# Will this change to a Trainium2 kernel pass its check?

The kernel runs 3 model parts in a row (glmedge, zamba, falcon3) on the 8 cores of one Trainium2 chip. It is written with Tile and Bass and kept as a source tree under src/, which a build step joins into one file. The check builds it, runs it in the instruction-level simulator with the race detector on, and compares the outputs with a reference. The source before the change passes.

## The change

~~~diff
--- a/src/glmedge/plan.py
+++ b/src/glmedge/plan.py
@@ -12,6 +12,7 @@
 V, K_T, Q_T = Place("temp_b", 3840, 256, TILES), Place("temp_b", 4608), Place("temp_b", 5376, 512, 2)
 PROBS, PROBS_T, MIXED = Place("temp_b", 6400, 1536, 2), Place("temp_b", 9472, 1536, 2), Place("temp_b", 12544, 512, TILES)
 SILU, HID, HID_T = Place("temp_a", 0, 768, 2), Place("temp_a", 1536, 768, 2), Place("temp_a", 3072, 1536, 2)
+AT_ONCE = 10
 class Glmedge:
     def __init__(self, k):
         self.k, self.w = k, k.of(NAME)
@@ -54,7 +55,10 @@
         k, w = self.k, self.w
         for tile, piece in self.wo.loads(w["w_o"]):
             k.stream.load(tile, piece)
-        for tile, piece in in_turn(self.gate.loads(w["w_gate"]), self.up.loads(w["w_up"])):
-            k.stream.load(tile, piece, run=2 * HIDDEN)
+        for n, (tile, piece) in enumerate(in_turn(self.gate.loads(w["w_gate"]), self.up.loads(w["w_up"]))):
+            if n < AT_ONCE:
+                k.stream.load(tile, piece, run=2 * HIDDEN)
+            else:
+                k.stream.add("gate and up", tile, piece, run=2 * HIDDEN)
         self.down.add("down", w["w_down"])
 
--- a/src/schedule.py
+++ b/src/schedule.py
@@ -44,6 +44,7 @@
     loom = k.loom
     first, second = Side(mlp.factor(k, g, 0)), Side(mlp.factor(k, g, 1))
     loom.until(lambda: first.done, first, last)
+    k.stream.need("gate and up")
     loom.weave(mlp.gate_up(k, g, 0, (0, 1)), second, last)
     k.read_rank()
     z.load_weights()
@@ -69,6 +70,7 @@
         yield wait
         if i in g.turned:
             break
+    yield 6000 if i else 2000
     yield from inproj.factors(k, z, i)
     yield 1000
     yield from end
@@ -98,13 +100,14 @@
         loom.weave(inproj.project_steps_and_states(k, z, i), *filter(None, [before]), *rest)
         first = Side(chain.decays_and_links(k, z, i))
         k.stream.need("values")
-        loom.weave(inproj.project_values(k, z, i), *filter(None, [before]), first, *rest)
+        loom.weave(inproj.project_values(k, z, i, (0, 1)), *filter(None, [before]), first, *rest)
         if before:
             loom.until(lambda: before.done, before, first, *rest)
             k.stream.need("out")
             loom.weave(out.project_out(k, z, i - 1), first, *rest)
             ends.append(Side(first_output() if i == 1 else zamba_finish.finish(k, z, i - 1, g.x2[i - 1])))
             rest = sides + ends
+        loom.weave(inproj.project_values(k, z, i, (2, 3)), first, *rest)
         before = Side(chain.values_and_mix(k, z, i))
         k.stream.need("gate")
         loom.weave(inproj.project_gate(k, z, i), first, before, *rest)
--- a/src/zamba/finish.py
+++ b/src/zamba/finish.py
@@ -1,12 +1,12 @@
 from src.common.exchange import sums
 from src.common.norms import rstd_of_parts
 from src.common.residual import X3, add_parts
-from src.common.types import ALU, BF16, OWN, P, TILES
+from src.common.types import ALU, BF16, OWN, P
 from src.zamba.config import ALL_CHANNELS, EPS
 def finish(k, z, i, x2):
     nc = k.nc
     yield k.exchange.left(("a", i))
-    total = yield from add_parts(k, k.exchange.a[i][:], on_pe=i == TILES - 1)
+    total = yield from add_parts(k, k.exchange.a[i][:], on_pe=i != 1)
     factor = z.stat(3)
     rstd_of_parts(k, factor[:], sums(k.exchange.a[i][:]), ALL_CHANNELS, EPS)
     x3 = z.x3[i] = k.arena.tile(X3, [P, OWN], BF16, "x3", i)
--- a/src/zamba/inproj.py
+++ b/src/zamba/inproj.py
@@ -33,15 +33,16 @@
         k.stream.mark = nc.tensor.matmul(bank[:, :P], z.wbc[:, n, :], k.exchange.operand(i, n), start=n == 0, stop=n == KT - 1)
         yield P
     to_tokens(k, z, i, z.row[i], slice(TILES_U - 1, TILES_U))
-def project_values(k, z, i):
+def project_values(k, z, i, tiles):
     bank = z.u_bank[i][0]
-    for m in range(TILES_U - 1):
+    for m in tiles:
         for n in range(KT):
             w = z.wval[n, m * P : m * P + P]
             to = bank[:, m * P : m * P + P]
             k.stream.mark = k.nc.tensor.matmul(to, w, k.exchange.operand(i, n), start=n == 0, stop=n == KT - 1)
             yield P
-    to_tokens(k, z, i, z.row[i], slice(0, TILES_U - 1))
+    if m == TILES_U - 2:
+        to_tokens(k, z, i, z.row[i], slice(0, TILES_U - 1))
 def project_gate(k, z, i):
     bank, _ = k.arena.pair("z")
     for n in range(KT):
~~~

## Review

The change touches the stream of weights, the schedule, the finish and the in-projection. This first look lists the files of the source tree. Which files hold the stream, the arena and the loom?

~~~text
$ wc -l src/*
    1 src/NAME
  206 src/build.py
   59 src/common/arena.py
   31 src/common/consts.py
   39 src/common/exchange.py
   25 src/common/kernel.py
   10 src/common/norms.py
   29 src/common/residual.py
   29 src/common/root.py
   11 src/common/softmax.py
    7 src/common/spec.py
   56 src/common/stream.py
   18 src/common/tables.py
    4 src/common/transposes.py
   12 src/common/types.py
   49 src/common/vectors.py
   33 src/common/weave.py
   34 src/falcon3/chain.py
   10 src/falcon3/config.py
   19 src/falcon3/finish.py
   27 src/falcon3/handover.py
   23 src/falcon3/keys.py
   38 src/falcon3/mix.py
   20 src/falcon3/out.py
   59 src/falcon3/plan.py
   25 src/falcon3/qkv.py
   36 src/falcon3/rope.py
   29 src/falcon3/scores.py
   36 src/glmedge/attention.py
   11 src/glmedge/config.py
   16 src/glmedge/finish.py
   47 src/glmedge/mlp.py
   59 src/glmedge/plan.py
   29 src/glmedge/prologue.py
   15 src/glmedge/qkv.py
   29 src/glmedge/rope.py
   18 src/glmedge/wo.py
   18 src/main.py
  123 src/schedule.py
   24 src/zamba/chain.py
   11 src/zamba/config.py
   19 src/zamba/conv.py
   31 src/zamba/decay.py
   17 src/zamba/finish.py
   52 src/zamba/inproj.py
   13 src/zamba/link.py
   37 src/zamba/mix.py
   27 src/zamba/out.py
   78 src/zamba/plan.py
 1649 total
~~~

The list shows src/common/stream.py, src/common/arena.py and src/common/weave.py as the likely holders of stream, arena and loom. How do load, add and need of the stream order the weight loads, and on which queue?

~~~text
$ cat -n src/common/stream.py | sed -n '1,56p'
1	from collections import deque
2	from concourse import mybir
3	from src.common.arena import Place
4	from src.common.types import BF16, P
5	DEPTH, RUN = 16, 2048
6	RATE = 220.0
7	BEHIND = mybir.DependencyInfo(mybir.DependencyClass.Sync, mybir.DependencyReason.DATA)
8	class Stream:
9	    def __init__(self, k):
10	        self.k, self.turn, self.queue = k, 0, deque()
11	        self.ring = [k.tc.alloc_semaphore(f"stream_{n}") for n in range(DEPTH)]
12	        self.mark = None
13	    def load(self, tile, *pieces, run=RUN):
14	        sem = self.ring[self.turn % DEPTH]
15	        self.turn += 1
16	        with self.k.tc.tile_critical(name=f"load_{self.turn}", done={(sem, 16 * len(pieces)): [tile]}) as section:
17	            for dst, src in pieces:
18	                self.k.nc.sync.dma_start(dst, src, max_dma_last_dim=run).then_inc(sem, 16)
19	        return section
20	    def add(self, label, tile, *pieces, run=RUN):
21	        self.queue.append((label, tile, pieces, run))
22	    def _next(self):
23	        _, tile, pieces, run = self.queue.popleft()
24	        section = self.load(tile, *pieces, run=run)
25	        if self.mark:
26	            self.k.tc.add_manual_dep(section, self.mark.ins.name, BEHIND, reason="the stream follows PE")
27	        return sum(dst.nbytes() for dst, _ in pieces)
28	    def flow(self):
29	        while True:
30	            yield self._next() / RATE if self.queue else 500
31	    def need(self, label):
32	        while any(one[0] == label for one in self.queue):
33	            self._next()
34	class Weight:
35	    VIEWS = {"tile": "(n p) c -> p n c", "run": "(p n) c -> p n c", "pair": "(r p j) c -> p r j c"}
36	    def __init__(self, k, place, name, rows, columns, each, order="tile"):
37	        self.k, self.each, self.order, self.tiles = k, each, order, []
38	        for first in range(0, rows // P, each):
39	            at = Place(place.region, place.offset + first * columns * 2)
40	            self.tiles.append(k.arena.tile(at, [P, each, columns], BF16, f"{name}_{first}"))
41	    def loads(self, source):
42	        pairs = self.order == "pair"
43	        view = source.rearrange(self.VIEWS[self.order], p=P, **({"j": 2} if pairs else {}))
44	        step = self.each // 2 if pairs else self.each
45	        for i, tile in enumerate(self.tiles):
46	            to = tile[:].rearrange("p (r j) c -> p r j c", j=2) if pairs else tile[:]
47	            yield tile, (to, view[:, i * step : i * step + step])
48	    def add(self, label, source):
49	        for tile, piece in self.loads(source):
50	            self.k.stream.add(label, tile, piece)
51	    def __getitem__(self, at):
52	        n, columns = at if isinstance(at, tuple) else (at, slice(None))
53	        return self.tiles[n // self.each][:, n % self.each, columns]
54	def in_turn(*each):
55	    for loads in zip(*each):
56	        yield from loads
~~~

stream.py lines 13-33 show that a load starts a nc.sync DMA with a semaphore from a ring, and that need pops the queue in order until no entry with the label remains. Where does schedule.py call need and the plans, and in which order?

~~~text
$ cat -n src/schedule.py | sed -n '1,80p'
1	from concourse import mybir
2	from src.common.weave import Side, drain
3	from src.falcon3 import chain as falcon3_chain, keys, rope as falcon3_rope
4	from src.falcon3.plan import Falcon3
5	from src.glmedge import attention, finish as glmedge_finish, mlp, prologue, qkv, wo
6	from src.glmedge.plan import Glmedge
7	from src.zamba import chain, finish as zamba_finish, inproj, out
8	from src.zamba.plan import Zamba
9	ENGINES = {getattr(mybir.EngineType, name) for name in ("PE", "Activation", "DVE", "Pool", "SP")}
10	def loads(k, g, z, f):
11	    g.load_first()
12	    g.load_rest()
13	    for layer in (g, z, f):
14	        layer.load_vectors()
15	def attention_part(k, g):
16	    loom, due = k.loom, k.exchange.due
17	    loom.weave(prologue.first_norm(k, g, 0))
18	    attend = []
19	    for i in range(3):
20	        norm = Side(prologue.first_norm(k, g, i + 1) if i < 2 else iter(()))
21	        loom.weave(qkv.project(k, g, i), norm, *attend)
22	        drain(norm)
23	        if i == 0:
24	            g.load_own()
25	            k.vectors.load()
26	        attend.append(Side(attention.attend(k, g, i)))
27	    loom.until(lambda: attend[1].done, *attend)
28	    loom.reach(due["a", 0], *attend)
29	    k.vectors.turn()
30	    loom.weave(wo.attention_out(k, g, 0), attend[2])
31	    norm = Side(wo.second_norm(k, g, 0))
32	    loom.until(lambda: norm.done, norm, attend[2])
33	    loom.reach(due["a", 1], attend[2])
34	    loom.weave(wo.attention_out(k, g, 1), attend[2])
35	    norm = Side(wo.second_norm(k, g, 1))
36	    loom.until(lambda: norm.done and attend[2].done, norm, attend[2])
37	    def last_tile():
38	        yield k.exchange.left(("a", 2))
39	        yield from wo.attention_out(k, g, 2, side=True)
40	        yield from wo.second_norm(k, g, 2)
41	        yield from mlp.factor(k, g, 2)
42	    return Side(last_tile())
43	def mlp_part(k, g, z, f, last):
44	    loom = k.loom
45	    first, second = Side(mlp.factor(k, g, 0)), Side(mlp.factor(k, g, 1))
46	    loom.until(lambda: first.done, first, last)
47	    loom.weave(mlp.gate_up(k, g, 0, (0, 1)), second, last)
48	    k.read_rank()
49	    z.load_weights()
50	    loom.until(lambda: last.done and second.done, second, last)
51	    z.make_constants()
52	    f.make_constants()
53	    sides, keys_0 = [], Side(keys.turn_keys(k, f, 0), 8000)
54	    for i in range(3):
55	        if i < 2:
56	            loom.weave(mlp.gate_up(k, g, i + 1, (0,)), keys_0, *sides)
57	        k.stream.need("down")
58	        loom.weave(mlp.turn_hidden(k, g, i, 0))
59	        loom.weave(mlp.turn_hidden(k, g, i, 1))
60	        loom.weave(mlp.down(k, g, i), *sides)
61	        sides.append(Side(finished(k, g, z, i), 3000 if i < 2 else 0))
62	        if i < 2:
63	            loom.weave(mlp.gate_up(k, g, i + 1, (1,)), keys_0, *sides)
64	    drain(keys_0)
65	    return sides
66	def finished(k, g, z, i):
67	    end = glmedge_finish.finish(k, g, i)
68	    for wait in end:
69	        yield wait
70	        if i in g.turned:
71	            break
72	    yield from inproj.factors(k, z, i)
73	    yield 1000
74	    yield from end
75	def zamba_part(k, g, z, f, sides):
76	    loom = k.loom
77	    z.start()
78	    turned = Side(keys.turn_keys(k, f, 1))
79	    ends, before = [turned], None
80	    def first_output():
~~~

schedule.py lines 41-65 show where the change inserts its need, between loom.until and gate_up; they drain down at line 57. What does the rest of zamba_part do with before, rest, ends and the stream labels?

~~~text
$ cat -n src/schedule.py | sed -n '75,123p'
75	def zamba_part(k, g, z, f, sides):
76	    loom = k.loom
77	    z.start()
78	    turned = Side(keys.turn_keys(k, f, 1))
79	    ends, before = [turned], None
80	    def first_output():
81	        end = zamba_finish.finish(k, z, 0, g.x2[0])
82	        for wait in end:
83	            if 0 in z.x3:
84	                break
85	            yield wait
86	        yield 3000
87	        while not turned.done:
88	            yield 500
89	        decode = falcon3_chain.decode(k, f, z.x3[0])
90	        yield next(decode)
91	        yield next(decode)
92	        yield from end
93	        yield from decode
94	    for i in range(3):
95	        loom.until(lambda: i in z.row, *sides, *ends)
96	        rest = sides + ends
97	        k.stream.need("states")
98	        loom.weave(inproj.project_steps_and_states(k, z, i), *filter(None, [before]), *rest)
99	        first = Side(chain.decays_and_links(k, z, i))
100	        k.stream.need("values")
101	        loom.weave(inproj.project_values(k, z, i), *filter(None, [before]), first, *rest)
102	        if before:
103	            loom.until(lambda: before.done, before, first, *rest)
104	            k.stream.need("out")
105	            loom.weave(out.project_out(k, z, i - 1), first, *rest)
106	            ends.append(Side(first_output() if i == 1 else zamba_finish.finish(k, z, i - 1, g.x2[i - 1])))
107	            rest = sides + ends
108	        before = Side(chain.values_and_mix(k, z, i))
109	        k.stream.need("gate")
110	        loom.weave(inproj.project_gate(k, z, i), first, before, *rest)
111	        loom.until(lambda: first.done, first, before, *rest)
112	    loom.until(lambda: before.done, before, *ends)
113	    loom.weave(out.project_out(k, z, 2), *ends)
114	    ends.append(Side(zamba_finish.finish(k, z, 2, g.x2[2])))
115	    loom.until(lambda: all(side.done for side in sides + ends), *sides, *ends)
116	def run(k):
117	    g, z, f = Glmedge(k), Zamba(k), Falcon3(k)
118	    with k.tc.manual_schedule(engines=ENGINES):
119	        loads(k, g, z, f)
120	        sides = mlp_part(k, g, z, f, attention_part(k, g))
121	        f.load_weights()
122	        falcon3_rope.spread_zero(k, f)
123	        zamba_part(k, g, z, f, sides)
~~~

The split of project_values leaves a gap between column tiles 0-1 and 2-3. What does inproj.py read and write before, within and after that gap?

~~~text
$ cat -n src/zamba/inproj.py | sed -n '1,52p'
1	from src.common.exchange import sums
2	from src.common.norms import rstd_of_parts
3	from src.common.types import ALU, BF16, F32, KT, P, WIDTH
4	from src.zamba.config import CHANNELS, EPS, HEADS, TAPS
5	from src.zamba.plan import DIAGONAL, FACTOR_ROW, SILU_Z, TILES_U
6	def factors(k, z, i):
7	    nc = k.nc
8	    factor = z.factor[i] = z.stat(i)
9	    rstd_of_parts(k, factor[:], sums(k.exchange.b[i][:]), WIDTH, EPS)
10	    diagonal = k.arena.tile(DIAGONAL, [P, 2, P], BF16, "diagonal", i)
11	    nc.vector.tensor_scalar_mul(diagonal[:, 0, :], k.consts.ident[:], factor[:])
12	    nc.vector.scalar_tensor_tensor(diagonal[:, 1, :], k.consts.ident[:], factor[:], diagonal[:, 0, :], ALU.mult, ALU.subtract)
13	    yield 1500
14	    bank = k.arena.single("factor_row")
15	    for part in range(2):
16	        nc.tensor.matmul(bank[:, :P], k.consts.ones[:], diagonal[:, part, :], start=part == 0, stop=part == 1)
17	    z.row[i] = k.arena.tile(FACTOR_ROW, [P, P], F32, "factor_row", i)
18	    nc.scalar.copy(z.row[i][:], bank[:, :P])
19	def to_tokens(k, z, i, row, tiles):
20	    count = tiles.stop - tiles.start
21	    raw = z.u_bank[i][tiles.start // (TILES_U - 1)][:, : count * P].rearrange("p (m f) -> p m f", m=count)
22	    out = z.u[:, tiles, TAPS - 1 + i * P : TAPS - 1 + i * P + P]
23	    k.nc.vector.tensor_tensor(out, raw, row[:].unsqueeze(1).to_broadcast([P, count, P]), ALU.mult)
24	def project_steps_and_states(k, z, i):
25	    nc = k.nc
26	    z.u_bank[i] = k.arena.pair("u")
27	    bank = z.u_bank[i][1]
28	    z.steps[i] = bank[:, P : P + HEADS]
29	    for n in range(KT):
30	        k.stream.mark = nc.tensor.matmul(z.steps[i], k.exchange.operand(i, n), z.wdt[:, n, :], start=n == 0, stop=n == KT - 1)
31	        yield 50
32	    for n in range(KT):
33	        k.stream.mark = nc.tensor.matmul(bank[:, :P], z.wbc[:, n, :], k.exchange.operand(i, n), start=n == 0, stop=n == KT - 1)
34	        yield P
35	    to_tokens(k, z, i, z.row[i], slice(TILES_U - 1, TILES_U))
36	def project_values(k, z, i):
37	    bank = z.u_bank[i][0]
38	    for m in range(TILES_U - 1):
39	        for n in range(KT):
40	            w = z.wval[n, m * P : m * P + P]
41	            to = bank[:, m * P : m * P + P]
42	            k.stream.mark = k.nc.tensor.matmul(to, w, k.exchange.operand(i, n), start=n == 0, stop=n == KT - 1)
43	            yield P
44	    to_tokens(k, z, i, z.row[i], slice(0, TILES_U - 1))
45	def project_gate(k, z, i):
46	    bank, _ = k.arena.pair("z")
47	    for n in range(KT):
48	        to = bank[:, :CHANNELS]
49	        k.stream.mark = k.nc.tensor.matmul(to, k.exchange.operand(i, n), z.wz[n], start=n == 0, stop=n == KT - 1)
50	        yield CHANNELS
51	    z.silu_z[i] = k.arena.tile(SILU_Z, [P, CHANNELS], BF16, "silu_z", i)
52	    k.tables.silu(z.silu_z[i][:], bank[:, :CHANNELS], scale=z.factor[i][:])
~~~

inproj.py lines 26-44 open the bank pair u, fill the values and close them with to_tokens at line 44; the change puts project_out between. How many bank pairs does arena.py hold, and how does a new pair wait for the old tile?

~~~text
$ cat -n src/common/arena.py | sed -n '1,59p'
1	from typing import NamedTuple
2	from concourse.bass import MemoryType
3	from src.common.types import BF16, F32, P
4	REGIONS = {
5	    "gate_up": 49152,
6	    "down": 24576,
7	    "qkv": 16384,
8	    "wo": 8192,
9	    "zin": 37120,
10	    "ring_a": 3 * 4128,
11	    "ring_b": 3 * 4128,
12	    "small_x": 1024,
13	    "const": 4288,
14	    "resid": 6784,
15	    "partial": 2 * 4128,
16	    "temp_a": 9216,
17	    "temp_b": 23072,
18	}
19	BANK = 2048
20	class Place(NamedTuple):
21	    region: str
22	    offset: int
23	    size: int = 0
24	    copies: int = 1
25	    def at(self, i):
26	        return START[self.region] + self.offset + (i % self.copies) * self.size
27	def starts():
28	    at, out = 0, {}
29	    for name, size in REGIONS.items():
30	        assert size % 32 == 0, name
31	        out[name] = at
32	        at += size
33	    return out
34	START = starts()
35	class Arena:
36	    MAIN, SIDE, SINGLE = (0, 2), (4,), (6, 7)
37	    def __init__(self, tc, stack):
38	        self.sbuf = stack.enter_context(tc.sbuf_pool(name="arena", bufs=1))
39	        self.psum = stack.enter_context(tc.psum_pool(name="banks", bufs=1))
40	        self.turn = {self.MAIN: 0, self.SIDE: 0, self.SINGLE: 0}
41	    def tile(self, place, shape, dtype, name, i=0):
42	        width = 4 if dtype == F32 else 2
43	        for n in shape[1:]:
44	            width *= n
45	        end = place.offset + (place.size * place.copies if place.size else width)
46	        assert end <= REGIONS[place.region] and (not place.size or width <= place.size), (name, end, width)
47	        return self.sbuf.tile(list(shape), dtype, name=f"{name}_{i}", offset=place.at(i))
48	    def _banks(self, name, slots, size, dtype):
49	        self.turn[slots] += 1
50	        at = slots[(self.turn[slots] - 1) % len(slots)] * BANK
51	        return self.psum.tile([P, size // (4 if dtype == F32 else 2)], dtype, name=name, offset=at)
52	    def pair(self, name):
53	        self.turn[self.MAIN] += 1
54	        at = self.MAIN[(self.turn[self.MAIN] - 1) % len(self.MAIN)]
55	        return [self.psum.tile([P, 512], F32, name=f"{name}_{n}", offset=(at + n) * BANK) for n in range(2)]
56	    def wide(self, name):
57	        return self._banks(name, self.SIDE, 2 * BANK, F32)
58	    def single(self, name, dtype=F32):
59	        return self._banks(name, self.SINGLE, BANK, dtype)
~~~

schedule.py line 105 now runs project_out while the values of the next tile are half filled. Which banks does out.py take, and what does it read and free?

~~~text
$ cat -n src/zamba/out.py | sed -n '1,27p'
1	from src.common.exchange import sums
2	from src.common.norms import sum_squares
3	from src.common.residual import PARTIAL
4	from src.common.transposes import turn
5	from src.common.types import ALU, BF16, CORES, OWN, P
6	from src.zamba.plan import MIX_T
7	def turn_gated(k, z, i):
8	    nc = k.nc
9	    gated, square = z.gated[i], z.stat(3)
10	    bank = k.arena.single("mix_t", BF16)[:].rearrange("p (n f) -> p n f", n=8)
11	    turn(nc, k.consts, bank, [gated[:, m * P : m * P + P] for m in range(4)])
12	    mix_t = z.mix_t[i] = k.arena.tile(MIX_T, [P, 4, P], BF16, "mix_t", i)
13	    nc.vector.tensor_tensor(mix_t[:], bank[:, :4, :], k.vectors["g_o"].unsqueeze(2).to_broadcast([P, 4, P]), ALU.mult)
14	    partial = z.partial = k.arena.tile(PARTIAL, [P, CORES, OWN + 2], BF16, "zpartial", i)
15	    sum_squares(nc, square[:], gated[:].rearrange("p (s c) -> p s c", s=2), partial[:, :2, :OWN])
16	    nc.vector.tensor_copy(sums(partial[:]), square[:].unsqueeze(1).to_broadcast([P, CORES, 1]))
17	def project_out(k, z, i):
18	    nc, partial, mix_t = k.nc, z.partial, z.mix_t[i]
19	    for half in range(2):
20	        for c, (bank, copy) in enumerate(zip(k.arena.pair("zout"), (nc.scalar.copy, nc.vector.tensor_copy))):
21	            first = half * 1024 + c * 512
22	            for m in range(4):
23	                w = z.wo[m, slice(first, first + 512)]
24	                k.stream.mark = nc.tensor.matmul(bank[:], mix_t[:, m, :], w, start=m == 0, stop=m == 3)
25	                yield 512
26	            copy(partial[:, first // OWN : first // OWN + 2, :OWN], bank[:].rearrange("p (s c) -> p s c", s=2))
27	    k.exchange.scatter(("a", i), k.exchange.a[i][:], partial[:])
~~~

The question of the banks needs every taker of them. Which lines of src/ take a pair or a single bank or make the pools, and under which names?

~~~text
$ grep -rnE 'arena\.(pair|single)|psum|\.singles|\.pairs' src
src/common/arena.py:39:        self.psum = stack.enter_context(tc.psum_pool(name="banks", bufs=1))
src/common/arena.py:51:        return self.psum.tile([P, size // (4 if dtype == F32 else 2)], dtype, name=name, offset=at)
src/common/arena.py:55:        return [self.psum.tile([P, 512], F32, name=f"{name}_{n}", offset=(at + n) * BANK) for n in range(2)]
src/common/vectors.py:10:        self.pair_raw, self.pairs = k.arena.tile(PAIRS_RAW, [P, OWNERS, 2], BF16, "pairs_raw"), k.arena.tile(PAIRS, [P, OWNERS, 2], F32, "pairs")
src/common/vectors.py:36:        k.nc.vector.tensor_copy(self.pairs[:, : self.end["pair"]], self.pair_raw[:, : self.end["pair"]])
src/common/vectors.py:37:        bank = k.arena.single("vectors_t", BF16)[:].rearrange("p (n f) -> p n f", n=8)
src/common/vectors.py:41:        bank = k.arena.single("spread")
src/common/vectors.py:45:        return self.pairs[:, self.at[name].start, :]
src/common/residual.py:11:        bank = k.arena.single("parts")
src/common/residual.py:25:    bank = k.arena.single("turned", BF16)[:].rearrange("p (n f) -> p n f", n=8)
src/zamba/mix.py:9:    bank = k.arena.single("val", BF16)
src/zamba/link.py:6:    bank = k.arena.single("cross")[:].rearrange("p (j f) -> p j f", j=4)
src/zamba/inproj.py:14:    bank = k.arena.single("factor_row")
src/zamba/inproj.py:26:    z.u_bank[i] = k.arena.pair("u")
src/zamba/inproj.py:46:    bank, _ = k.arena.pair("z")
src/zamba/decay.py:25:    sums = k.arena.single("sums")
src/zamba/conv.py:5:    bank = k.arena.single("conv")
src/zamba/out.py:10:    bank = k.arena.single("mix_t", BF16)[:].rearrange("p (n f) -> p n f", n=8)
src/zamba/out.py:20:        for c, (bank, copy) in enumerate(zip(k.arena.pair("zout"), (nc.scalar.copy, nc.vector.tensor_copy))):
src/glmedge/prologue.py:12:        bank = k.arena.single("x_t", BF16)[:].rearrange("p (n f) -> p n f", n=8)
src/glmedge/mlp.py:15:    banks = [k.arena.pair("gate_up") for _ in halves]
src/glmedge/mlp.py:31:    bank = k.arena.single("hid_t", BF16)[:].rearrange("p (n f) -> p n f", n=8)
src/glmedge/mlp.py:40:        for c, (bank, copy) in enumerate(zip(k.arena.pair("down"), (nc.scalar.copy, nc.vector.tensor_copy))):
src/glmedge/rope.py:24:    bank = k.arena.single("qk_t", BF16)[:].rearrange("p (n f) -> p n f", n=8)
src/glmedge/attention.py:25:    bank = k.arena.single("probs_t", BF16)[:].rearrange("p (n f) -> p n f", n=8)
src/glmedge/attention.py:30:    mix = k.arena.single("mix")
src/glmedge/wo.py:5:    bank = k.arena.wide("wo") if side else k.arena.pair("wo")[0]
src/glmedge/qkv.py:5:    bank, _ = k.arena.pair("qkv")
src/falcon3/mix.py:8:    bank = k.arena.single("fprobs_t", BF16)[:].rearrange("p (n f) -> p n f", n=8)
src/falcon3/mix.py:19:    spread = k.arena.single("p_new")
src/falcon3/mix.py:26:    out = k.arena.single("fmix")[:, : 2 * ROWS].rearrange("p (n r) -> p n r", n=2)
src/falcon3/handover.py:8:    bank = k.arena.single("rows_t", BF16)[:].rearrange("p (n f) -> p n f", n=8)
src/falcon3/handover.py:17:    total = k.arena.single("fsums")
src/falcon3/rope.py:24:    bank = k.arena.single("fqk_t", BF16)[:].rearrange("p (n f) -> p n f", n=8)
src/falcon3/finish.py:6:    bank = k.arena.single("fsum")
src/falcon3/scores.py:8:    new, bank = k.arena.single("new_scores"), k.arena.single("fscores")
src/falcon3/qkv.py:19:    bank = k.arena.single("fqkv")
src/falcon3/out.py:7:    bank = k.arena.single("fwo")
src/falcon3/keys.py:18:        bank = k.arena.single("keys_bank", BF16)[:].rearrange("p (n f) -> p n f", n=8)
~~~

arena.py lines 36 and 52-55 give two pairs at banks 0 and 2 in turn, and out.py line 20 takes two pairs, so the second zout pair returns to the banks of u. What do the pages on Tile say of tiles at an explicit offset and of release?

~~~text
$ grep -rnE 'releas|deadlock|manual_schedule|overlap' docs
(library or docs, not printed)
~~~

The grep in docs pointed to docs/trainium-docs/programming-models/02-tile.md lines 36-87, where hand-placed tiles may overlap and Tile adds waits. What does that page say of an older tile when a newer one is written on its bytes?

~~~text
$ cat -n docs/trainium-docs/programming-models/02-tile.md | sed -n '26,100p'
(library or docs, not printed)
~~~

The page 02-tile.md, line 48, states that the first write of a hand-placed tile waits for the last use of tiles written earlier on its bytes. Does manual_schedule keep each engine in program order, so that a wait on a later PE instruction closes a cycle?

~~~text
$ grep -rnE 'manual_schedule|Deadlock detected' docs/trainium-docs/programming-models
(library or docs, not printed)
~~~

02-tile.md lines 184 and 206 answer yes: inside the region each listed engine issues in written order, and the compile stops with a deadlock where the pool slot awaited by one instruction is freed by nothing but an instruction written after it on the same engine. schedule.py line 9 lists PE. The next hazard is the queued gate and up: which lines of mlp.py read gate and up, and does factor read them before the new need?

~~~text
$ cat -n src/glmedge/mlp.py | sed -n '1,47p'
1	from src.common.exchange import sums
2	from src.common.norms import rstd_of_parts
3	from src.common.residual import PARTIAL
4	from src.common.transposes import turn
5	from src.common.types import ALU, BF16, CORES, KT, OWN, P, WIDTH
6	from src.glmedge.config import EPS, HIDDEN
7	from src.glmedge.plan import FACTORS, HID, HID_T, SILU
8	HALF, BLOCKS = HIDDEN // 2, HIDDEN // P
9	def factor(k, g, i):
10	    yield k.exchange.left(("b", i))
11	    g.factor[i] = g.stat(i, place=FACTORS)
12	    rstd_of_parts(k, g.factor[i][:], sums(k.exchange.b[i][:]), WIDTH, EPS)
13	def gate_up(k, g, i, halves):
14	    nc = k.nc
15	    banks = [k.arena.pair("gate_up") for _ in halves]
16	    for n in range(KT):
17	        x = k.exchange.operand(i, n)
18	        for half, bank in zip(halves, banks):
19	            at = slice(half * HALF, half * HALF + HALF)
20	            for to, w in zip(bank, (g.gate, g.up)):
21	                k.stream.mark = nc.tensor.matmul(to[:, :HALF], x, w[n, at], start=n == 0, stop=n == KT - 1)
22	        yield 2 * HALF * len(halves)
23	    for half, (gate, up) in zip(halves, banks):
24	        silu = k.arena.tile(SILU, [P, HALF], BF16, "silu", half)
25	        k.tables.silu(silu[:], gate[:, :HALF], scale=g.factor[i][:])
26	        hid = g.hid[i, half] = k.arena.tile(HID, [P, HALF], BF16, "hid", half)
27	        nc.vector.scalar_tensor_tensor(hid[:], up[:, :HALF], g.factor[i][:], silu[:], ALU.mult, ALU.mult)
28	def turn_hidden(k, g, i, half):
29	    if half == 0:
30	        g.hid_t[i] = k.arena.tile(HID_T, [P, BLOCKS, P], BF16, "hid_t", i)
31	    bank = k.arena.single("hid_t", BF16)[:].rearrange("p (n f) -> p n f", n=8)
32	    turn(k.nc, k.consts, bank, [g.hid[i, half][:, m * P : m * P + P] for m in range(BLOCKS // 2)])
33	    to = g.hid_t[i][:, half * BLOCKS // 2 : (half + 1) * BLOCKS // 2, :]
34	    (k.nc.scalar.copy if half else k.nc.vector.tensor_copy)(to, bank[:, : BLOCKS // 2, :])
35	    yield HALF
36	def down(k, g, i):
37	    nc = k.nc
38	    partial = k.arena.tile(PARTIAL, [P, CORES, OWN + 2], BF16, "partial", i)
39	    for half in range(2):
40	        for c, (bank, copy) in enumerate(zip(k.arena.pair("down"), (nc.scalar.copy, nc.vector.tensor_copy))):
41	            first = half * 1024 + c * 512
42	            for m in range(BLOCKS):
43	                w = g.down[m, slice(first, first + 512)]
44	                k.stream.mark = nc.tensor.matmul(bank[:], g.hid_t[i][:, m, :], w, start=m == 0, stop=m == BLOCKS - 1)
45	                yield 512
46	            copy(partial[:, first // OWN : first // OWN + 2, :OWN], bank[:].rearrange("p (s c) -> p s c", s=2))
47	    k.exchange.scatter(("a", i), k.exchange.a[i][:, :, :OWN], partial[:, :, :OWN])
~~~

mlp.py line 21 reads gate and up in gate_up, which schedule.py starts after the new need; factor reads neither. Line 206 of 02-tile.md says that a pool slot freed by nothing but an instruction written behind its taker, on the taker's own engine, stops the compile. Together with arena.py lines 36 and 52-55 and out.py lines 19-25, this decides the split of project_values.

## Verdict

1. The change splits project_values into parts (0, 1) and (2, 3) and runs project_out(i - 1) between them. It also queues later gate and up loads, delays factors and sums zamba's tile 0 on PE, as tile 2 was before.
2. Before, to_tokens (inproj.py line 44) had finished with u before schedule.py line 105.
3. Now at i = 1 the pair u is still needed. arena.py lines 36 and 52-55 alternate between banks 0-1 and 2-3. out.py lines 19-20 take two pairs: the first zout pair is the other one, the second returns to u's banks. The grep of arena.pair shows takers in qkv, wo, mlp, inproj and out.
4. The first matmul of the second zout pair must wait for the last use of u (02-tile.md line 48), but parts 2 and 3 and to_tokens are written later. schedule.py line 9 lists PE, so PE keeps the written order: a cycle, and so a deadlock. This weighs most and fires.
5. Gate and up: need pops the queue until no entry with the label remains, and mlp.py line 21 reads them after the new need. So gate and up are closed.

Forecast: deadlock.

## The check

~~~text
tile_stack_glmedge_zamba_falcon3.py: 47 modules, 1499 lines
E   concourse.bass_interp.DeadlockException: Deadlock detected!
E   Tile zout_0_2327 (needed by I-2329, InstMatmult from src/zamba/out.py:24) is waiting for a slot of tag 'offset=4096 bytes=2048 bufs=1 align_bytes=32' of pool 'banks' (bufs=1); all of that tag's slots are held by u_0_2128.
E   If the tiles on a line above must be live at the same time, raise bufs= for their tag or give some of them another tag.
E   If tiles on the same bytes must be live at the same time, give one of them other bytes, for example with offset= or a larger ring window.
Core 0 deadlocked waiting for tile slot zout_0_2327 (space=PSUM, bytes=262144, tag=Some("offset=4096 bytes=2048 bufs=1 align_bytes=32_banks_98")) in I-2329
(cores stuck: [0]; every core's waits and its program are in check.log)
1 failed
~~~

## Finding the cause

The check named a tile-slot deadlock: zout_0 at bank 2 is held by u_0, as the verdict had it. Moving u off the rotating pairs needs every user of its banks. Which lines of src/ use u_bank, steps, wide, or the bank named own in mix.py?

~~~text
$ grep -rnE 'u_bank|z\.steps|\.wide\(|\bown\b ?=|\bown,|\bSIDE\b' src
src/common/arena.py:36:    MAIN, SIDE, SINGLE = (0, 2), (4,), (6, 7)
src/common/arena.py:40:        self.turn = {self.MAIN: 0, self.SIDE: 0, self.SINGLE: 0}
src/common/arena.py:57:        return self._banks(name, self.SIDE, 2 * BANK, F32)
src/build.py:67:        self.own = bound(n for n in self.tree.body if n not in self.drop)
src/zamba/mix.py:16:    both = k.arena.wide("mix")
src/zamba/mix.py:17:    own, before = both[:, :CHANNELS], both[:, 512:]
src/zamba/mix.py:29:        nc.vector.tensor_tensor(inter[:], own, inter[:], ALU.add)
src/zamba/mix.py:32:        nc.vector.tensor_tensor(gated[:], own, z.silu_z[i][:], ALU.mult)
src/zamba/inproj.py:21:    raw = z.u_bank[i][tiles.start // (TILES_U - 1)][:, : count * P].rearrange("p (m f) -> p m f", m=count)
src/zamba/inproj.py:26:    z.u_bank[i] = k.arena.pair("u")
src/zamba/inproj.py:27:    bank = z.u_bank[i][1]
src/zamba/inproj.py:28:    z.steps[i] = bank[:, P : P + HEADS]
src/zamba/inproj.py:30:        k.stream.mark = nc.tensor.matmul(z.steps[i], k.exchange.operand(i, n), z.wdt[:, n, :], start=n == 0, stop=n == KT - 1)
src/zamba/inproj.py:37:    bank = z.u_bank[i][0]
src/zamba/decay.py:7:    nc.vector.scalar_tensor_tensor(x[:], z.steps[i], z.factor[i][:], z.bias, ALU.mult, ALU.add)
src/zamba/decay.py:21:    bank = k.arena.wide("exponents")
src/zamba/plan.py:20:        self.fade, self.decays, self.cross, self.row, self.steps, self.u_bank, self.val_t, self.gated, self.mix_t = {}, {}, {}, {}, {}, {}, {}, {}, {}
src/glmedge/plan.py:52:        own = self.w["x"][:, bass.ds(self.k.early_rank * OWN, OWN)].rearrange("(i p) c -> p i c", p=P)
src/glmedge/attention.py:10:    scores = k.arena.wide("scores")[:].rearrange("p (h s) -> p h s", h=HEADS)
src/glmedge/wo.py:5:    bank = k.arena.wide("wo") if side else k.arena.pair("wo")[0]
src/falcon3/scores.py:24:    stats, own = f.tile(STATS, [P, 4], F32, "fstats"), f.tile(PROBS, [P, BATCH], F32, "own_new")
~~~

u_bank is set up in zamba/plan.py line 20 and used in inproj.py, and decay.py line 7 reads its second bank as z.steps. mix.py line 16 and decay.py line 21 take the wide banks, so u would likely meet them there; zout can keep its one other pair for both halves. Does each queued load in src/ have a need before its readers?

~~~text
$ grep -rnE 'stream\.(need|add|load|mark|flow)|\.need\(|\.add\("|loom\.stream|add\(' src
src/schedule.py:47:    k.stream.need("gate and up")
src/schedule.py:58:        k.stream.need("down")
src/schedule.py:99:        k.stream.need("states")
src/schedule.py:102:        k.stream.need("values")
src/schedule.py:106:            k.stream.need("out")
src/schedule.py:112:        k.stream.need("gate")
src/common/stream.py:20:    def add(self, label, tile, *pieces, run=RUN):
src/common/stream.py:48:    def add(self, label, source):
src/common/stream.py:50:            self.k.stream.add(label, tile, piece)
src/common/kernel.py:19:        self.loom.stream = Side(self.stream.flow())
src/build.py:29:            out.add(n.name)
src/build.py:36:                out.add(n.id)
src/build.py:38:                out.add(n.name)
src/build.py:90:            top and self.strong.add(home)
src/build.py:96:                top and self.strong.add(home)
src/build.py:176:        seen.add(a)
src/build.py:182:        begun.add(name)
src/zamba/inproj.py:30:        k.stream.mark = nc.tensor.matmul(z.steps[i], k.exchange.operand(i, n), z.wdt[:, n, :], start=n == 0, stop=n == KT - 1)
src/zamba/inproj.py:33:        k.stream.mark = nc.tensor.matmul(bank[:, :P], z.wbc[:, n, :], k.exchange.operand(i, n), start=n == 0, stop=n == KT - 1)
src/zamba/inproj.py:42:            k.stream.mark = k.nc.tensor.matmul(to, w, k.exchange.operand(i, n), start=n == 0, stop=n == KT - 1)
src/zamba/inproj.py:50:        k.stream.mark = k.nc.tensor.matmul(to, k.exchange.operand(i, n), z.wz[n], start=n == 0, stop=n == KT - 1)
src/zamba/plan.py:64:        k, w, add = self.k, self.w, self.k.stream.add
src/zamba/plan.py:72:        add("states", self.wdt, *((by_j(self.wdt[:], tiles, j), by_j(w["w_dt"], rows, j)) for j in range(2)))
src/zamba/plan.py:73:        add("states", self.wbc, *((by_j(self.wbc[:, :, at], tiles, j), by_j(source, rows, j)) for source, at in both for j in range(2)))
src/zamba/plan.py:75:            add("values", tile, *((dst[:, :, j], src[:, :, j]) for j in range(2)))
src/zamba/plan.py:76:        self.wz.add("gate", w["w_z"])
src/zamba/plan.py:78:        self.wo.add("out", w["w_o"])
src/zamba/out.py:24:                k.stream.mark = nc.tensor.matmul(bank[:], mix_t[:, m, :], w, start=m == 0, stop=m == 3)
src/glmedge/mlp.py:21:                k.stream.mark = nc.tensor.matmul(to[:, :HALF], x, w[n, at], start=n == 0, stop=n == KT - 1)
src/glmedge/mlp.py:44:                k.stream.mark = nc.tensor.matmul(bank[:], g.hid_t[i][:, m, :], w, start=m == 0, stop=m == BLOCKS - 1)
src/glmedge/plan.py:34:        load = lambda *args: k.stream.load(*args, run=4096)
src/glmedge/plan.py:57:            k.stream.load(tile, piece)
src/glmedge/plan.py:60:                k.stream.load(tile, piece, run=2 * HIDDEN)
src/glmedge/plan.py:62:                k.stream.add("gate and up", tile, piece, run=2 * HIDDEN)
src/glmedge/plan.py:63:        self.down.add("down", w["w_down"])
src/glmedge/wo.py:8:        k.stream.mark = nc.tensor.matmul(bank[:, :OWN], mixed, g.wo[n], start=n == 0, stop=n == KT - 1)
src/glmedge/qkv.py:10:            k.stream.mark = nc.tensor.matmul(bank[:, at], x, w[n], start=first, stop=last, skip_group_check=True)
src/falcon3/chain.py:15:    k.stream.need("falcon3 qkv")
src/falcon3/chain.py:26:    k.stream.need("falcon3 values")
src/falcon3/chain.py:29:    k.stream.need("falcon3 out")
(44 lines in all)
~~~

The grep shows a need for each Zamba label and for three of falcon3, and at i = 1 first_output is now appended to ends ahead of parts 2 and 3 of project_values. Where do keys and values of falcon3 get loaded, and which bytes do these tiles take over from gate, up and down?

~~~text
$ cat -n src/falcon3/plan.py | sed -n '1,59p'
1	from src.common.arena import Place
2	from src.common.stream import Weight
3	from src.common.types import ALU, BF16, P, WIDTH
4	from src.falcon3.config import BATCH, FIRST, HEAD, HEADS, NAME, STEP
5	WQ, WK, WV, WO = Place("gate_up", 0), Place("gate_up", 16384), Place("gate_up", 24576), Place("gate_up", 32768)
6	VALUES, KEYS_T = Place("down", 0), (Place("wo", 0), Place("down", 16384))
7	SEL, SEL_X, BY_ROW = Place("const", 3968), Place("const", 4000), Place("const", 4224)
8	KEYS = Place("temp_b", 0, 2048, 2), Place("temp_a", 0, 2048, 2)
9	BY_COS, BY_SIN, TURNED, V_NEW, PART = (Place("temp_a", at) for at in (0, 1024, 2048, 2560, 0))
10	Q_SPREAD, SCORES, PROBS = Place("temp_a", 4096), Place("temp_a", 4096), Place("temp_a", 5152)
11	X_T, OUT = Place("temp_a", 6144), Place("temp_a", 6144)
12	Q_T, K_NEW, DIAGONAL, P_NEW, MIX_T, FACTOR, STATS, SQUARES, PROBS_T = (
13	    Place("temp_a", at) for at in (7168, 7296, 7360, 7424, 7488, 7616, 7680, 7712, 5696)
14	)
15	ROWS_T, SENT = Place("temp_a", 7840), Place("temp_a", 3072)
16	class Falcon3:
17	    def __init__(self, k):
18	        self.k, self.w, self.keys = k, k.of(NAME), {}
19	    def tile(self, place, shape, dtype, name):
20	        return self.k.arena.tile(place, shape, dtype, name)
21	    def load_vectors(self):
22	        w, v = self.w, self.k.vectors
23	        v.pair("g_a_falcon", w["g_a"])
24	        for name in ("cos", "sin"):
25	            v.spread(name, w[name][0, :])
26	    def make_constants(self):
27	        nc = self.k.nc
28	        self.cos, self.sin = self.k.vectors.on_all("cos"), self.k.vectors.on_all("sin")
29	        nc.vector.memset(self.cos[96:, :], 1.0)
30	        nc.vector.memset(self.sin[96:, :], 0.0)
31	        self.by_row = self.tile(BY_ROW, [P, HEADS, 4, 4], BF16, "by_row")
32	        self.sel, self.sel_x = self.tile(SEL, [P, 4, 4], BF16, "sel"), self.tile(SEL_X, [P, 2, BATCH], BF16, "sel_x")
33	        self._ones(self.by_row, [[-16, HEADS], [-36, 4], [-1, 4]], 0)
34	        self._ones(self.sel, [[-36, 4], [-1, 4]], 0)
35	        self._ones(self.sel, [[-36, 4], [-1, 4]], -16, clear=False)
36	        self._ones(self.sel_x, [[-STEP * BATCH, 2], [-STEP, BATCH]], -FIRST)
37	    def _ones(self, tile, pattern, base, clear=True):
38	        if clear:
39	            self.k.nc.vector.memset(tile[:], 0.0)
40	        self.k.nc.gpsimd.affine_select(
41	            out=tile[:], in_=tile[:], compare_op=ALU.not_equal, fill=1.0, base=base, pattern=pattern, channel_multiplier=1
42	        )
43	    def load_weights(self):
44	        k, w = self.k, self.w
45	        self.wq, self.wk, self.wv = (
46	            Weight(k, at, f"f{name}", WIDTH, n, 2, "pair") for at, name, n in ((WQ, "wq", HEADS * HEAD), (WK, "wk", HEAD), (WV, "wv", HEAD))
47	        )
48	        for weight, name in ((self.wq, "w_q"), (self.wk, "w_k"), (self.wv, "w_v")):
49	            weight.add("falcon3 qkv", w[name])
50	        self.values = []
51	        for first in range(0, BATCH, 4):
52	            tile = self.tile(Place(VALUES.region, VALUES.offset + first * 1024), [P, 4, 2 * HEAD], BF16, f"values{first}")
53	            source = self.cached("v_past", slice(first, first + 4))
54	            k.stream.add("falcon3 values", tile, *((tile[:, b, :], source[:, b, :]) for b in range(4)))
55	            self.values.append(tile)
56	        self.wo = Weight(k, WO, "fwo", HEADS * HEAD, WIDTH, 1)
57	        self.wo.add("falcon3 out", w["w_o"])
58	    def cached(self, name, batches):
59	        return self.w[name][batches].rearrange("b o (p n) e -> p b (o n e)", p=P)
~~~

falcon3/plan.py lines 43-57 queue qkv, values and out, placed in the regions gate_up and down (lines 5-6); the keys are not loaded in these lines. first_output takes two steps of decode before it goes on with the finish. What does chain.py of falcon3 do in each step, and which need precedes which reader?

~~~text
$ cat -n src/falcon3/chain.py | sed -n '1,34p'
1	from src.falcon3.finish import finish, store
2	from src.falcon3.handover import pick_rows, send_rows
3	from src.falcon3.mix import mix, spread_new, turn_probs
4	from src.falcon3.out import project_out
5	from src.falcon3.qkv import operand, project
6	from src.falcon3.rope import rotate, to_dimensions
7	from src.falcon3.scores import attend
8	def decode(k, f, x3):
9	    rows, squares = pick_rows(k, f, x3)
10	    yield 1000
11	    send_rows(k, f, rows, squares)
12	    yield k.exchange.left("rows")
13	    operand(k, f)
14	    yield 2500
15	    k.stream.need("falcon3 qkv")
16	    turned, v_new = rotate(k, f, project(k, f))
17	    yield 2500
18	    q_t, k_new = to_dimensions(k, f, turned)
19	    yield 1500
20	    probs = attend(k, f, q_t, k_new)
21	    yield 5000
22	    probs_t, diagonal = turn_probs(k, f, probs)
23	    yield 1200
24	    p_new = spread_new(k, f, diagonal)
25	    yield 700
26	    k.stream.need("falcon3 values")
27	    mixed = mix(k, f, probs_t, p_new, v_new)
28	    yield 1000
29	    k.stream.need("falcon3 out")
30	    project_out(k, f, mixed)
31	    yield k.exchange.left("falcon3") + 1500
32	    finish(k, f, x3)
33	    yield 9000
34	    store(k)
~~~

The falcon3 lines show that decode calls need before project, mix and project_out, so the earlier first_output likely opens no read ahead of a load there. The printed lines leave one proven cause, the second zout pair. Does the check pass when both halves of project_out use one pair?

The message names zout_0 at offset 4096, needed by the matmul at out.py line 24, whose slot u_0 holds. Pairs alternate between offsets 0 and 4096 (arena.py lines 36 and 52-55). project_out took one pair for each half (out.py lines 19-20), so the second returns to the pair that project_steps_and_states gave to u. The change moved parts 2 and 3 of project_values, with the to_tokens that last reads u, behind project_out in schedule.py. PE keeps the written order (schedule.py line 9), so the second half waits for u to end, while the matmuls that end u stand behind it. One pair, reused by both halves, stays off the banks of u and keeps the split.

~~~diff
--- a/src/zamba/out.py
+++ b/src/zamba/out.py
@@ -16,8 +16,9 @@
     nc.vector.tensor_copy(sums(partial[:]), square[:].unsqueeze(1).to_broadcast([P, CORES, 1]))
 def project_out(k, z, i):
     nc, partial, mix_t = k.nc, z.partial, z.mix_t[i]
+    banks = k.arena.pair("zout")
     for half in range(2):
-        for c, (bank, copy) in enumerate(zip(k.arena.pair("zout"), (nc.scalar.copy, nc.vector.tensor_copy))):
+        for c, (bank, copy) in enumerate(zip(banks, (nc.scalar.copy, nc.vector.tensor_copy))):
             first = half * 1024 + c * 512
             for m in range(4):
                 w = z.wo[m, slice(first, first + 512)]
~~~

The build should get past the slot of zout_0, because both halves share the pair that u does not hold and each second matmul group waits for the earlier copy from its bank. The check likely passes; the remaining risk is the order on the SP queue, which was not worked through.

~~~text
tile_stack_glmedge_zamba_falcon3.py: 47 modules, 1500 lines
Relative error of output 0 in the simulator: 4.297e-03
Relative error of output 1 in the simulator: 6.472e-03
Relative error of output 2 in the simulator: 7.220e-03
1 passed
~~~

The fix was run again with one part left out at a time (lines of the changed kernel):
- src/zamba/out.py:19: needed; without it: E   NameError: name 'banks' is not defined
- src/zamba/out.py:20: needed; without it: E   concourse.bass_interp.DeadlockException: Deadlock detected!

## Why

The build stopped in a deadlock: tile zout_0, needed by the matmul at src/zamba/out.py:24, waited for the slot at offset 4096 that u_0 held. In src/common/arena.py pairs alternate between offsets 0 and 4096, and project_out took one pair per half, so its second pair fell on the banks of u. The change in src/schedule.py wrote project_out ahead of parts 2 and 3 of project_values and of their to_tokens; inside the manual_schedule region PE, a listed engine, issues in written order (02-tile.md). With one pair for both halves the check passed; with only the edit at out.py:20 left out a deadlock returned, its tiles not printed. In these runs a zout tile on u's bytes written ahead of u's remaining matmuls failed, while orders that finished u before its bytes were taken again held.

Read before the verdict: src/common/stream.py:1-56, src/schedule.py:1-80, src/schedule.py:75-123, src/zamba/inproj.py:1-52, src/common/arena.py:1-59, src/zamba/out.py:1-27, docs/trainium-docs/programming-models/02-tile.md:26-100, src/glmedge/mlp.py:1-47.
